# Will this change to a Trainium2 kernel pass its check?

The kernel runs 3 model parts in a row (pe, gru, lumina) on the 8 cores of one Trainium2 chip. It is written with Tile and Bass and kept as a source tree under src/, which a build step joins into one file. The check builds it, runs it in the instruction-level simulator with the race detector on, and compares the outputs with a reference. The source before the change passes.

## The change

~~~diff
--- a/src/common/lanes.py
+++ b/src/common/lanes.py
@@ -1,12 +1,13 @@
 from contextlib import contextmanager
-ENGINES = ("tensor", "vector", "scalar", "gpsimd")
+ENGINES = ("tensor", "vector", "scalar", "gpsimd", "sync")
 class Lanes:
     def __init__(self, kit, name):
         self.kit, self.name = kit, name
-        self.sems = {e: kit.tc.alloc_semaphore(f"{name}_{e}") for e in ENGINES}
+        self.sems = {e: kit.tc.alloc_semaphore(f"{name}_{e}") for e in ENGINES[:4]}
         self.count = dict.fromkeys(ENGINES, 0)
         self.seen = {(a, b): 0 for a in ENGINES for b in ENGINES}
         self.last, self.unmarked = {}, {e: set() for e in ENGINES}
+        self.extra = []
     @contextmanager
     def section(self):
         done = {}
@@ -15,6 +16,8 @@
             for tensor, marks in self.last.items():
                 for engine, n in marks.items():
                     done.setdefault((self.sems[engine], n), []).append(self.kit.arena.placed[tensor][:])
+            for key, tile in self.extra:
+                done.setdefault(key, []).append(tile[:])
             assert not any(self.unmarked.values()), f"unmarked at the end: {self.unmarked}"
     def _waits(self, engine, after):
         need = {}
@@ -52,6 +55,10 @@
     def pool(self, method, *args, after=(), mark=True, **kwargs):
         after = [*after, ("gpsimd", self.count["gpsimd"])]
         return self._emit("gpsimd", method, after, mark, (), args, kwargs)
+    def sp(self, method, *args, after=(), **kwargs):
+        for other, n in self._waits("sync", after):
+            self.kit.nc.sync.wait_ge(self.sems[other], n)
+        return getattr(self.kit.nc.sync, method)(*args, **kwargs)
     def group(self, out, pairs, after=(), **kwargs):
         pairs = list(pairs)
         for i, (lhsT, rhs) in enumerate(pairs):
--- a/src/common/stream.py
+++ b/src/common/stream.py
@@ -16,6 +16,15 @@
         with self.kit.tc.tile_critical(name=f"load{self.n}", done={(sem, 16): [tile[:]] for sem in sems}):
             for sem, (out, src) in zip(sems, pieces):
                 queue.dma_start(out=out, in_=src).then_inc(sem, 16)
+    def load_in(self, L, items, after):
+        n = 0
+        for tile, parts in items:
+            for part in parts:
+                for out, src in _pieces(*part):
+                    sem = self.ring[n]
+                    n += 1
+                    L.sp("dma_start", out=out, in_=src, after=after).then_inc(sem, 16)
+                    L.extra.append(((sem, 16), tile))
 def _pieces(out, src):
     if len(out.shape) < 3:
         return [(out, src)]
--- a/src/lumina/front.py
+++ b/src/lumina/front.py
@@ -3,7 +3,7 @@
 from src.common.warm import warm
 from src.gru import outputs as gru_outputs
 from src.gru.config import SEQ
-from src.lumina import attention, heads
+from src.lumina import attention, heads, load, modulate
 from src.lumina.config import DH, HEADS, KD, KX, OWN, SPLIT, T, TT
 class Front:
     def __init__(self, kit):
@@ -26,10 +26,13 @@
     kit.exchange.gather(lu.nall[:], kit.gru.n[:].rearrange("p k t -> p (k t)"), "R p c -> S p R c", hold=True)
 def run(kit):
     f = Front(kit)
+    gains, late = modulate.gains(f.L), load.late_weights(kit)
     with f.L.section():
         tail = gru_outputs.other_steps(f.L, kit, [f.psum[:, 3], f.psum[:, 4]])
         warm(f.L, f.psum[:, 5], kit.lumina.wqkv[:, 0, 0:512], 6)
+        gains()
         heads.shape_input(f)
+        kit.stream.load_in(f.L, late, [f.ready[0]])
         heads.project(f)
         heads.rotate_and_root(f)
         heads.norm_and_turn(f)
--- a/src/lumina/modulate.py
+++ b/src/lumina/modulate.py
@@ -1,33 +1,44 @@
-from src.common.matmul import accumulate
 from src.common.names import ACTF, ALU, BF, F32, P
 from src.lumina.config import KD, MOD_TILES, MODS
-def silu_of_condition(kit):
-    nc, lu, arena = kit.nc, kit.lumina, kit.arena
-    lu.cols.turn(nc, arena.bank("lu_modbank", [P, 1024], BF), kit.const.ident)
-    cond = lu.cols.cols_of("cond")
-    work = arena.tile("lu_silu", [P, 3, KD], F32)
-    a, b, s = (work[:, i, :] for i in range(3))
-    nc.vector.tensor_scalar_min(a, cond, 0.0)
-    nc.vector.tensor_scalar_max(b, cond, 0.0)
-    nc.scalar.activation(out=a, in_=a, func=ACTF.Exp)
-    nc.scalar.activation(out=b, in_=b, func=ACTF.Exp, scale=-1.0)
-    nc.vector.tensor_tensor(out=b, in0=a, in1=b, op=ALU.add)
-    nc.vector.reciprocal(b, b)
-    nc.vector.tensor_tensor(out=s, in0=a, in1=b, op=ALU.mult)
-    lu.silu = arena.tile("lu_silub", [P, KD], BF)
-    nc.vector.tensor_tensor(out=lu.silu[:], in0=s, in1=cond, op=ALU.mult)
-def modulate(kit):
-    nc, lu, arena = kit.nc, kit.lumina, kit.arena
-    bank = arena.bank("lu_modbank", [P, MOD_TILES], F32)
-    for m in range(MOD_TILES):
-        accumulate(kit, bank[:, m : m + 1], ((lu.wmod[:, k, P * m : P * m + P], lu.silu[:, k : k + 1]) for k in range(KD)))
-    own = arena.tile("lu_modown", [P, MOD_TILES], F32)
-    nc.vector.tensor_tensor(out=own[:], in0=bank[:], in1=lu.cols.cols_of("b_mod"), op=ALU.add)
-    lu.mods = arena.tile("lu_mods", [P, 8, MOD_TILES], F32)
-    kit.exchange.gather(lu.mods[:], own[:], "R p m -> S p R m")
-    lu.more = arena.tile("lu_more", [P, 2, KD], F32)
-    for i, m in enumerate((1, 4)):
-        nc.vector.tensor_scalar_add(lu.more[:, i, :], mod(kit, m), 1.0)
+class Modulation:
+    def __init__(self, kit, L):
+        arena = kit.arena
+        self.kit, self.L, self.m = kit, L, 0
+        self.work = arena.tile("lu_silu", [P, 3, KD], F32)
+        self.silu = arena.tile("lu_silub", [P, KD], BF)
+        self.own = arena.tile("lu_modown", [P, MOD_TILES], F32)
+    def silu_of_condition(self, bank, after):
+        L, cols = self.L, self.kit.lumina.cols
+        turned = L.turn(bank[:, : cols.n], cols.rows[:], after=after, mark=True)
+        read = L.dve("tensor_copy", out=cols.cols[:], in_=bank[:, : cols.n], after=[turned])
+        cond = cols.cols_of("cond")
+        a, b, s = (self.work[:, i, :] for i in range(3))
+        low = L.dve("tensor_scalar_min", a, cond, 0.0, after=[read])
+        high = L.dve("tensor_scalar_max", b, cond, 0.0)
+        low = L.act("activation", out=a, in_=a, func=ACTF.Exp, after=[low])
+        high = L.act("activation", out=b, in_=b, func=ACTF.Exp, scale=-1.0, after=[high])
+        mark = L.dve("tensor_tensor", out=b, in0=a, in1=b, op=ALU.add, after=[low, high])
+        mark = L.dve("reciprocal", b, b, after=[mark])
+        mark = L.dve("tensor_tensor", out=s, in0=a, in1=b, op=ALU.mult, after=[mark])
+        self.ready = L.dve("tensor_tensor", out=self.silu[:], in0=s, in1=cond, op=ALU.mult, after=[mark])
+        return read
+    def piece(self, bank, n, after):
+        w = self.kit.lumina.wmod
+        for m in range(self.m, self.m + n):
+            pairs = [(w[:, k, P * m : P * m + P], self.silu[:, k : k + 1]) for k in range(KD)]
+            self.mark = self.L.group(bank[:, m : m + 1], pairs, after=[self.ready, *after])
+        self.m += n
+    def finish(self, bank):
+        assert self.m == MOD_TILES
+        return self.L.dve("tensor_tensor", out=self.own[:], in0=bank, in1=self.kit.lumina.cols.cols_of("b_mod"), op=ALU.add, after=[self.mark])
+    def gather(self):
+        lu = self.kit.lumina
+        lu.mods = self.kit.arena.tile("lu_mods", [P, 8, MOD_TILES], F32)
+        self.kit.exchange.gather(lu.mods[:], self.own[:], "R p m -> S p R m")
+def gains(L):
+    lu = L.kit.lumina
+    lu.more = L.kit.arena.tile("lu_more", [P, 2, KD], F32)
+    return lambda: [L.dve("tensor_scalar_add", lu.more[:, i, :], mod(L.kit, m), 1.0) for i, m in enumerate((1, 4))]
 def mod(kit, m):
     assert 0 <= m < MODS
     return kit.lumina.mods[:].rearrange("p r i -> p (r i)")[:, KD * m : KD * m + KD]
--- a/src/lumina/plan.py
+++ b/src/lumina/plan.py
@@ -2,7 +2,7 @@
 from src.common.lay import lay, lay_banks
 from src.lumina.config import D, DH, FF, HEADS, KD, KF, KX, MOD_TILES, OWN, QKV, T
 BUFS = [
-    *lay(54 * KB, ("lu_wmod", KD * MOD_TILES * 128 * 2, "setup", "lu_mod")),
+    *lay(54 * KB, ("lu_wmod", KD * MOD_TILES * 128 * 2, "setup", "pe_attn")),
     *lay(
         86 * KB,
         ("lu_wqkv", KD * QKV * 2, "gru_drive", "lu_qkv"),
@@ -19,7 +19,7 @@
         ("lu_yT", KD * OWN * 2, "lu_out", "lu_out"),
         ("lu_mix", 8 * 2 * OWN * 2, "lu_qkv", "lu_swap"),
     ),
-    *lay(22 * KB, ("lu_wgu", KD * 2 * FF * 2, "gru_steps", "lu_ffn")),
+    *lay(22 * KB, ("lu_wgu", KD * 2 * FF * 2, "lu_enter", "lu_ffn")),
     *lay(
         196 * KB,
         ("lu_nall", 8 * KX * OWN * 2, "gru_drive", "lu_qkv"),
@@ -63,7 +63,6 @@
     *lay(189 * KB + 512, ("lu_sums", KD * OWN * 4, "lu_out", "lu_out")),
 ]
 BANKS = [
-    *lay_banks(2, ("lu_modbank", 1, "lu_mod", "lu_mod")),
     *lay_banks(0, ("lu_front", 8, "lu_qkv", "lu_attn")),
     *lay_banks(0, ("lu_back", 4, "lu_oproj", "lu_spread")),
     *lay_banks(0, ("lu_mlp", 5, "lu_ffn", "lu_ffn"), ("lu_mlp2", 3, "lu_ffn", "lu_ffn")),
--- a/src/memory.py
+++ b/src/memory.py
@@ -3,7 +3,7 @@
 from src.lumina import plan as lumina_plan
 from src.pe import plan as pe_plan
 STAGES = (
-    "setup pe_norm pe_qkv pe_attn lu_mod pe_swap pe_oproj pe_up pe_down pe_out gru_drive gru_steps gru_out "
+    "setup pe_norm pe_qkv pe_attn pe_swap pe_oproj pe_up pe_down pe_out gru_drive gru_steps gru_out "
     "lu_enter lu_qkv lu_attn lu_swap lu_oproj lu_spread lu_ffn lu_reduce lu_out"
 ).split()
 CONSTANTS = lay(
@@ -22,13 +22,13 @@
     ("pe_low", 2 * 8, "pe_norm", "pe_attn"),
     ("pe_inv", 2 * 16, "pe_norm", "pe_attn"),
     ("pe_bias", 3 * 4, "pe_norm", "pe_attn"),
-    ("lu_rows", 256, "setup", "lu_mod"),
-    ("lu_cols", 21 * 4, "setup", "lu_mod"),
-    ("lu_silu", 3 * 12 * 4, "setup", "lu_mod"),
-    ("lu_silub", 12 * 2, "setup", "lu_mod"),
-    ("lu_modown", 9 * 4, "lu_mod", "pe_swap"),
+    ("lu_rows", 256, "setup", "pe_attn"),
+    ("lu_cols", 21 * 4, "setup", "pe_attn"),
+    ("lu_silu", 3 * 12 * 4, "setup", "pe_attn"),
+    ("lu_silub", 12 * 2, "setup", "pe_attn"),
+    ("lu_modown", 9 * 4, "setup", "pe_swap"),
     ("lu_mods", 72 * 4, "setup", "lu_out"),
-    ("lu_more", 24 * 4, "lu_mod", "lu_out"),
+    ("lu_more", 24 * 4, "lu_enter", "lu_out"),
     ("lu_root", 2 * 24, "lu_qkv", "lu_qkv"),
     ("lu_trig", 2 * 2 * 32 * 2, "setup", "gru_steps"),
     ("lu_gains", 2 * 64 * 2, "setup", "gru_steps"),
--- a/src/pe/ffn.py
+++ b/src/pe/ffn.py
@@ -1,18 +1,31 @@
 from src.common.names import ACTF, ALU, P
 from src.pe.config import FF, KD, KF
+FIRST = 6
 def up(b):
     L, pe = b.L, b.kit.pe
     b.gelu = []
     part = FF // 4
     scaled = L.dve("tensor_tensor", out=pe.bias_down[:], in0=pe.cols.cols_of("b_down"), in1=pe.cols.cols_of("ls_m"), op=ALU.mult)
-    for m in range(KF):
+    slots = [b.banks.take() for _ in range(FIRST)]
+    for k in range(KD):
+        for m, (slot, bank, free) in enumerate(slots):
+            w, at = pe.wup[P * m // part], P * m % part
+            flags = dict(start=k == 0, stop=k == KD - 1, after=[b.h2_ready[k], *free], mark=k == KD - 1)
+            mark = L.pe("matmul", bank, lhsT=w[:, k, at : at + P], rhs=b.h2[:, k, :], **flags)
+            if k == KD - 1:
+                _gelu(b, m, slot, bank, mark)
+    for m in range(FIRST, KF):
         w, at = pe.wup[P * m // part], P * m % part
         slot, bank, free = b.banks.take()
-        mark = L.group(bank, ((w[:, k, at : at + P], b.h2[:, k, :]) for k in range(KD)), after=[*b.h2_ready, *free])
-        b.gelu.append(L.act("activation", out=b.hid[:, m], in_=bank, func=ACTF.Gelu_apprx_tanh, bias=pe.cols.col("b_up", m), after=[mark]))
-        b.banks.give(slot, b.gelu[-1])
-        if m < KD:
-            b.shifted = L.dve("tensor_scalar", out=pe.x1[:, m], in0=pe.x1[:, m], scalar1=pe.bias_down[:, m : m + 1], scalar2=None, op0=ALU.add, after=[scaled])
+        mark = L.group(bank, ((w[:, k, at : at + P], b.h2[:, k, :]) for k in range(KD)), after=free)
+        _gelu(b, m, slot, bank, mark)
+        if m - FIRST < KD:
+            x1 = pe.x1[:, m - FIRST]
+            b.shifted = L.dve("tensor_scalar", out=x1, in0=x1, scalar1=pe.bias_down[:, m - FIRST : m - FIRST + 1], scalar2=None, op0=ALU.add, after=[scaled])
+def _gelu(b, m, slot, bank, mark):
+    bias = b.kit.pe.cols.col("b_up", m)
+    b.gelu.append(b.L.act("activation", out=b.hid[:, m], in_=bank, func=ACTF.Gelu_apprx_tanh, bias=bias, after=[mark]))
+    b.banks.give(slot, b.gelu[-1])
 def down(b):
     L, pe = b.L, b.kit.pe
     part = KF // 8
--- a/src/pe/finish.py
+++ b/src/pe/finish.py
@@ -17,14 +17,13 @@
         self.free = [self.L.dve("tensor_copy", out=out, in_=self.bank[:HALF, :512], after=[mark])]
 def send(kit):
     pe = kit.pe
-    out = kit.outs[0][:, :].rearrange("(t s j) f -> s t j f", s=8, j=SPAN)
-    for t in range(TILES):
-        half, at = divmod(t * SPAN, HALF)
-        kit.nc.sync.dma_start(out=out[0, t], in_=pe.ytok[at : at + SPAN, half])
     pe.sent = ToRank0(kit, "pe", [2, HALF, D], "a p f -> p a f")
     pe.sent.send(pe.ytok[:])
 def store(kit):
     out = kit.outs[0][:, :].rearrange("(t s j) f -> s t j f", s=8, j=SPAN)
+    for t in range(TILES):
+        half, at = divmod(t * SPAN, HALF)
+        kit.nc.gpsimd.dma_start(out=out[0, t], in_=kit.pe.ytok[at : at + SPAN, half])
     def write(queue, parts):
         rows = parts.rearrange("s a (t j) f -> s (a t) j f", j=SPAN)
         for t in range(TILES):
--- a/src/pe/front.py
+++ b/src/pe/front.py
@@ -1,10 +1,12 @@
 from src.common.lanes import Lanes, Ring
 from src.common.names import BF, F32, P
+from src.lumina.modulate import Modulation
 from src.pe import attention, norm, qkv
 from src.pe.config import CHUNKS, D, HEADS, KD, SPAN, T, TILES
 UNITS = attention.UNITS
 EARLY = 1
 AHEAD = ((4, 3, 3, 3, 3), (3, 3, 3, 2, 2), (3, 3, 3, 2, 2), (2, 2, 1, 1, 1), (1, 1, 1, 1, 1), (0,) * 5)
+MOD_UNITS = (1, 2, 3)
 class Front:
     def __init__(self, kit):
         arena, pe = kit.arena, kit.pe
@@ -29,6 +31,8 @@
         self.smax = Ring([self.psum[:, 6], self.psum[:, 7]])
         self.free = {bank: [] for bank in range(8)}
         self.stats, self.evac = {}, {}
+        self.mod = Modulation(kit, self.L)
+        self.modbank = self.psum[:, 4, 300:309]
         self.projected, self.ready = {}, {}
         self.reduced, self.joined, self.row, self.exp, self.mixed, self.divided = {}, {}, {}, {}, {}, {}
     def bf16(self, bank):
@@ -45,11 +49,13 @@
         qkv.fold_norm(f)
         qkv.fill_rows(f)
         qkv.trig_tables(f)
+        f.free[4] = [f.mod.silu_of_condition(f.bf16(4), f.free[4])]
         todo = _maxima(f)
         _project(f, 0, turn=(2, 3, 4, 5), stats=(4, 5))
         _project(f, 1, turn=(6, 7, 8, 9), stats=(6, 7, 8, 9))
         _project(f, 2, todo=todo)
         _attend(f, todo)
+    return f.mod
 def _project(f, c, turn=(), todo=None, stats=()):
     turn = list(turn)
     for t in stats[::2]:
@@ -103,10 +109,14 @@
                 next(todo)
             if pair == 1 and u > 1 and u % HEADS:
                 attention.store(f, u - 2)
+            if u in MOD_UNITS and pair == 0:
+                f.mod.piece(f.modbank, 3, f.free[4])
             if u and pair >= 1:
                 attention.mix(f, u - 1, pair - 1)
         if u:
             attention.divide(f, u - 1)
+        if u == MOD_UNITS[-1]:
+            f.free[4] = [f.mod.finish(f.modbank)]
     for i in range(attention.unit(last)[4]):
         attention.mix(f, last, i)
     attention.divide(f, last)
--- a/src/pe/outproj.py
+++ b/src/pe/outproj.py
@@ -26,17 +26,11 @@
 def second_norm(b):
     L, pe = b.L, b.kit.pe
     centered, root = b.norm.center(2)
+    rstd = b.norm.rstd(1)
     b.h2_ready = []
-    half = KD // 2
-    gained = [L.dve("tensor_scalar_mul", b.c[:, k], b.c[:, k], pe.cols.col("g_m", k), after=[*centered, b.norm.squared]) for k in range(KD)]
-    for i in range(2):
-        here = slice(half * i, half * i + half)
-        mark = L.dve("tensor_tensor", out=b.c[:, here], in0=b.c[:, here], in1=b.norm.rstd(half), op=ALU.mult, after=[root, *gained])
-        for k in range(half * i, half * i + half):
-            bias = pe.cols.col("b_m", k)
-            if k % 4:
-                done = L.act("activation", out=b.h2[:, k], in_=b.c[:, k], func=ACTF.Identity, bias=bias, after=[mark])
-            else:
-                done = L.dve("tensor_scalar_add", b.h2[:, k], b.c[:, k], bias, after=[mark])
-            b.h2_ready.append(done)
+    for k in range(KD):
+        gain, bias = pe.cols.col("g_m", k), pe.cols.col("b_m", k)
+        c = b.c[:, k]
+        mark = L.dve("scalar_tensor_tensor", out=c, in0=c, scalar=gain, in1=rstd[:, 0], op0=ALU.mult, op1=ALU.mult, after=[root, *centered, b.norm.squared])
+        b.h2_ready.append(L.act("activation", out=b.h2[:, k], in_=c, func=ACTF.Identity, bias=bias, after=[mark]))
 
--- a/src/pe/qkv.py
+++ b/src/pe/qkv.py
@@ -25,7 +25,7 @@
 def join_bias(f):
     L, cols = f.L, f.kit.pe.cols
     bank = f.bf16(4)
-    turned = L.turn(bank[:, : cols.n], cols.rows[:], mark=True)
+    turned = L.turn(bank[:, : cols.n], cols.rows[:], after=f.free[4], mark=True)
     mark = L.dve("tensor_copy", out=cols.cols[:], in_=bank[:, : cols.n], after=[turned])
     for i, name in enumerate(("b_q", "b_k", "b_v")):
         done = L.dve("tensor_tensor", out=f.bias[:, i : i + 1], in0=f.psum[:, 5, i : i + 1], in1=cols.col(name), op=ALU.add, after=[mark, *f.free[5]])
--- a/src/schedule.py
+++ b/src/schedule.py
@@ -7,7 +7,6 @@
 from src.lumina import front as lu_front
 from src.lumina import load as lu_load
 from src.lumina import mlp as lu_mlp
-from src.lumina import modulate as lu_modulate
 from src.lumina import rope as lu_rope
 from src.pe import back as pe_back
 from src.pe import finish as pe_finish
@@ -29,15 +28,15 @@
     lu_load.small_loads(kit)
     kit.stream.load(lu_load.mod_weights(kit))
     kit.stream.load(pe_load.early_weights(kit))
-    pe_front.run(kit)
+    mod = pe_front.run(kit)
     kit.stream.load(pe_load.own_rows(kit, pid))
     kit.stream.load(pe_load.late_weights(kit))
     pe_outproj.swap(kit)
     pe_norm.own_residual(kit)
     gru_load.small_loads(kit)
     gru_drive.first_state(kit)
-    lu_modulate.silu_of_condition(kit)
-    lu_modulate.modulate(kit)
+    mod.gather()
+    kit.tc.no_sync_barrier()
     lu_load.trig_loads(kit)
     lu_rope.tables(kit)
     kit.stream.load(pe_load.up_weights(kit, "pe_wup2", 2))
@@ -47,7 +46,6 @@
     kit.stream.load(lu_load.early_weights(kit), depth=4)
     gru_run.run(kit)
     pe_finish.send(kit)
-    kit.stream.load(lu_load.late_weights(kit), depth=4)
 def lumina_layer(kit):
     lu_front.gather(kit)
     kit.tc.no_sync_barrier()
~~~

## Review

The diff gives Lanes a fifth engine name, sync, with no semaphore of its own, an extra list for the done map, and a method sp. The first question is how section, _waits, _emit and group use count, seen, last and sems, and whether the key in extra fits the done map.

~~~text
$ cat -n src/common/lanes.py | sed -n '1,80p'
1	from contextlib import contextmanager
2	ENGINES = ("tensor", "vector", "scalar", "gpsimd")
3	class Lanes:
4	    def __init__(self, kit, name):
5	        self.kit, self.name = kit, name
6	        self.sems = {e: kit.tc.alloc_semaphore(f"{name}_{e}") for e in ENGINES}
7	        self.count = dict.fromkeys(ENGINES, 0)
8	        self.seen = {(a, b): 0 for a in ENGINES for b in ENGINES}
9	        self.last, self.unmarked = {}, {e: set() for e in ENGINES}
10	    @contextmanager
11	    def section(self):
12	        done = {}
13	        with self.kit.tc.tile_critical(name=self.name, done=done):
14	            yield self
15	            for tensor, marks in self.last.items():
16	                for engine, n in marks.items():
17	                    done.setdefault((self.sems[engine], n), []).append(self.kit.arena.placed[tensor][:])
18	            assert not any(self.unmarked.values()), f"unmarked at the end: {self.unmarked}"
19	    def _waits(self, engine, after):
20	        need = {}
21	        for other, n in after:
22	            if n > self.seen[engine, other]:
23	                need[other] = max(n, need.get(other, 0))
24	        for other, n in need.items():
25	            self.seen[engine, other] = n
26	        return list(need.items())
27	    def _emit(self, engine, method, after, mark, operands, args, kwargs):
28	        waits = self._waits(engine, after)
29	        issuer = getattr(self.kit.nc, engine)
30	        attach = 0 if engine == "tensor" else 1
31	        for other, n in waits[attach:]:
32	            issuer.wait_ge(self.sems[other], n)
33	        ins = getattr(issuer, method)(*args, **kwargs)
34	        for other, n in waits[:attach]:
35	            ins.wait_op(self.sems[other], n, "sem-ge")
36	        names = self.unmarked[engine]
37	        names.update(ap.tensor.name for ap in (*args, *kwargs.values(), *operands) if hasattr(ap, "tensor"))
38	        if not mark:
39	            return None
40	        ins.then_inc(self.sems[engine], 1)
41	        self.count[engine] += 1
42	        for name in names:
43	            self.last.setdefault(name, {})[engine] = self.count[engine]
44	        names.clear()
45	        return (engine, self.count[engine])
46	    def pe(self, method, *args, after=(), mark=False, **kwargs):
47	        return self._emit("tensor", method, after, mark, (), args, kwargs)
48	    def dve(self, method, *args, after=(), mark=True, **kwargs):
49	        return self._emit("vector", method, after, mark, (), args, kwargs)
50	    def act(self, method, *args, after=(), mark=True, **kwargs):
51	        return self._emit("scalar", method, after, mark, (), args, kwargs)
52	    def pool(self, method, *args, after=(), mark=True, **kwargs):
53	        after = [*after, ("gpsimd", self.count["gpsimd"])]
54	        return self._emit("gpsimd", method, after, mark, (), args, kwargs)
55	    def group(self, out, pairs, after=(), **kwargs):
56	        pairs = list(pairs)
57	        for i, (lhsT, rhs) in enumerate(pairs):
58	            last = i == len(pairs) - 1
59	            mark = self.pe("matmul", out, lhsT=lhsT, rhs=rhs, start=i == 0, stop=last, after=after if i == 0 else (), mark=last, **kwargs)
60	        return mark
61	    def turn(self, out, in_, after=(), mark=False):
62	        rows, base = in_.shape[0], in_.base_partition()
63	        ident = self.kit.const.ident[base : base + rows, base : base + rows]
64	        return self.pe("transpose", out=out, in_=in_, identity=ident, after=after, mark=mark)
65	class Ring:
66	    def __init__(self, bufs, free=None):
67	        self.bufs = bufs
68	        self.free = free or [[] for _ in bufs]
69	        self.at = -1
70	    def take(self):
71	        self.at = (self.at + 1) % len(self.bufs)
72	        return self.at, self.bufs[self.at], self.free[self.at]
73	    def give(self, at, *marks):
74	        self.free[at] = list(marks)
~~~

Section puts each tensor's last mark per engine into done, keyed by semaphore and count, and _waits skips marks already seen; extra keyed by ring semaphore and 16 fits that map. The diff starts load_in after f.ready[0], beside heads.shape_input. What does f.ready[0] mark, and which tiles are read before it?

~~~text
$ cat -n src/lumina/heads.py | sed -n '1,60p'
1	from src.common.names import ACTF, ALU, BF, P
2	from src.common.norms import inverse_root
3	from src.gru.config import SEQ
4	from src.lumina.config import DH, EPS, HEADS, KD, KX, T, TT
5	from src.lumina.modulate import mod
6	QK = 2 * HEADS * DH
7	def shape_input(f):
8	    L, lu = f.L, f.kit.lumina
9	    nall = lu.nall[:].rearrange("p r (k i j) -> p k r i j", k=KX, j=SEQ)
10	    gain, shift = lu.more[:, 0, :], mod(f.kit, 0)
11	    f.ready = []
12	    for i in range(KD):
13	        out = f.hT[:, i].rearrange("p (i r j) -> p r i j", r=8, j=SEQ)
14	        g, s = gain[:, i : i + 1], shift[:, i : i + 1]
15	        if i % 3 == 2:
16	            done = L.act("activation", out=out, in_=nall[:, i % KX], func=ACTF.Identity, bias=s, scale=g)
17	        else:
18	            done = L.dve("tensor_scalar", out=out, in0=nall[:, i % KX], scalar1=g, scalar2=s, op0=ALU.mult, op1=ALU.add)
19	        f.ready.append(done)
20	def project(f):
21	    L, w = f.L, f.kit.lumina.wqkv
22	    f.projected = {}
23	    for k in range(KD):
24	        for t in range(TT):
25	            here = f.hT[:, k, P * t : P * t + P]
26	            flags = dict(start=k == 0, stop=k == KD - 1, after=[f.ready[k]], mark=k == KD - 1)
27	            f.projected[t, "qk"] = L.pe("matmul", f.psum[:, t, :QK], lhsT=here, rhs=w[:, k, :QK], **flags)
28	            f.projected[t, "v"] = L.pe("matmul", f.psum[:, (2, 7)[t], : QK // 2], lhsT=here, rhs=w[:, k, QK:], **flags)
29	def _views(f, t):
30	    return f.psum[:, t, :QK].rearrange("p (q h e) -> p q h e", q=2, h=HEADS), f.square[:, t], f.unit[:, t], f.root[:, t], f.crossed[:, t]
31	def squares(f, t, after):
32	    L = f.L
33	    qk, square, _, root, _ = _views(f, t)
34	    for q in range(2):
35	        for h in range(HEADS):
36	            mark = L.act("activation", out=square[:, q, h], in_=qk[:, q, h], func=ACTF.Square, accum_out=root[:, q, h : h + 1], after=[f.projected[t, "qk"], *after])
37	    f.rooted[t] = inverse_root(L, root, root, EPS, 1.0 / DH, [mark])
38	    f.values = L.act("copy", out=f.v[:, t], in_=f.psum[:, (2, 7)[t], : QK // 2], after=[f.projected[t, "v"]])
39	    return mark
40	def rotate(f, t, after):
41	    L, lu = f.L, f.kit.lumina
42	    qk, _, unit, _, crossed = _views(f, t)
43	    ready = [f.projected[t, "qk"], *after]
44	    table = lu.straight[:, t].rearrange("p q i two -> p q (i two)")[:, :, None, :].to_broadcast([P, 2, HEADS, DH])
45	    straight = L.dve("tensor_tensor", out=unit, in0=qk, in1=table, op=ALU.mult, after=ready)
46	    pairs = qk.rearrange("p q h (i two) -> p q h i two", two=2)
47	    out = crossed.rearrange("p q h (i two) -> p q h i two", two=2)
48	    for two in range(2):
49	        table = lu.crossed[:, t, :, None, :, two].to_broadcast([P, 2, HEADS, DH // 2])
50	        mark = L.dve("tensor_tensor", out=out[:, :, :, :, two], in0=pairs[:, :, :, :, 1 - two], in1=table, op=ALU.mult, after=ready)
51	    f.rotated[t] = L.dve("tensor_tensor", out=unit, in0=unit, in1=crossed, op=ALU.add, after=[straight, mark])
52	    return mark
53	def rotate_and_root(f):
54	    f.rotated, f.rooted = {}, {}
55	    first = squares(f, 0, [])
56	    second = rotate(f, 1, [])
57	    rotate(f, 0, [first])
58	    squares(f, 1, [second])
59	def norm_and_turn(f):
60	    L = f.L
~~~

The lanes lines answered how done is filled. The diff also moves the late_weights call into front.run; which tiles, parts and piece counts does the function in the lumina load module produce, and are the sources already-loaded or plain inputs?

~~~text
$ cat -n src/lumina/load.py | sed -n '1,70p'
1	from src.common.columns import Columns
2	from src.common.names import BF, P
3	from src.common.stream import whole
4	from src.lumina.config import D, DH, FF, KD, KF, MOD_TILES, QKV, SPLIT, T
5	def small_loads(kit):
6	    ins = kit.ins
7	    vectors = [("cond", ins["lumina_cond"][0, :]), ("b_mod", ins["lumina_b_mod"])]
8	    kit.lumina.cols = Columns(kit.nc, kit.arena, kit.nc.gpsimd, "lu_rows", "lu_cols", vectors)
9	def trig_loads(kit):
10	    nc, ins, lu, arena = kit.nc, kit.ins, kit.lumina, kit.arena
11	    lu.trig = arena.tile("lu_trig", [P, 2, T // P, DH // 2], BF)
12	    lu.gains = arena.tile("lu_gains", [P, 2, DH], BF)
13	    for i, name in enumerate(("cos", "sin")):
14	        nc.gpsimd.dma_start(out=lu.trig[:, i], in_=ins[f"lumina_{name}"][:, :].rearrange("(t p) i -> p t i", p=P))
15	    for i, name in enumerate(("g_qn", "g_kn")):
16	        nc.gpsimd.dma_start(out=lu.gains[:, i], in_=ins[f"lumina_{name}"][:].partition_broadcast(P))
17	def mod_weights(kit):
18	    lu = kit.lumina
19	    lu.wmod = kit.arena.tile("lu_wmod", [P, KD, MOD_TILES * P], BF)
20	    return [whole(lu.wmod, kit.ins["lumina_w_mod"][:, :].rearrange("(k p) n -> p k n", p=P))]
21	def early_weights(kit):
22	    ins, lu, arena = kit.ins, kit.lumina, kit.arena
23	    out = []
24	    lu.wqkv = arena.tile("lu_wqkv", [P, KD, QKV], BF)
25	    srcs = [ins[f"lumina_w_{w}"][:, :].rearrange("(k p) n -> p k n", p=P) for w in "qkv"]
26	    n = QKV // 3
27	    out.append((lu.wqkv, [(lu.wqkv[:, :, n * i : n * i + n], src) for i, src in enumerate(srcs)]))
28	    rows = ins["lumina_w_o"][:, :].rearrange("(r a p) n -> p (r a) n", a=2, p=SPLIT)
29	    lu.wo = [arena.tile("lu_wo", [SPLIT, 8, D], BF, i, 2) for i in range(2)]
30	    out += [whole(tile, rows[:, 8 * i : 8 * i + 8]) for i, tile in enumerate(lu.wo)]
31	    lu.wdown = arena.tile("lu_wdown", [P, KF, D], BF)
32	    out.append(whole(lu.wdown, ins["lumina_w_down"][:, :].rearrange("(k p) n -> p k n", p=P)))
33	    return out
34	def late_weights(kit):
35	    ins, lu = kit.ins, kit.lumina
36	    lu.wgu = kit.arena.tile("lu_wgu", [P, KD, 2, FF], BF)
37	    srcs = [ins[f"lumina_w_{w}"][:, :].rearrange("(k p) n -> p k n", p=P) for w in ("gate", "up")]
38	    return [(lu.wgu, [(lu.wgu[:, :, i], src) for i, src in enumerate(srcs)])]
~~~

f.ready[0] is the vector mark of i=0, lines 13 to 19. The scalar op of i=2 at line 16 reads lu_more with no after, while the diff now writes lu_more on vector inside the section. Sources of late_weights are kernel inputs, two parts. How are ring semaphores reused by load?

~~~text
$ cat -n src/common/stream.py | sed -n '1,50p'
1	from src.common.names import nbytes
2	PIECE = 4096
3	class Stream:
4	    def __init__(self, kit, queue, depth):
5	        self.kit, self.queue, self.n = kit, queue, 0
6	        self.ring = [kit.tc.alloc_semaphore(f"stream{i}") for i in range(depth)]
7	    def load(self, items, queue=None, depth=None):
8	        ring = self.ring[:depth]
9	        for tile, parts in items:
10	            pieces = [piece for part in parts for piece in _pieces(*part)]
11	            for first in range(0, len(pieces), len(ring)):
12	                self._start(tile, pieces[first : first + len(ring)], queue or self.queue, ring)
13	    def _start(self, tile, pieces, queue, ring):
14	        sems = [ring[(self.n + i) % len(ring)] for i in range(len(pieces))]
15	        self.n += len(pieces)
16	        with self.kit.tc.tile_critical(name=f"load{self.n}", done={(sem, 16): [tile[:]] for sem in sems}):
17	            for sem, (out, src) in zip(sems, pieces):
18	                queue.dma_start(out=out, in_=src).then_inc(sem, 16)
19	def _pieces(out, src):
20	    if len(out.shape) < 3:
21	        return [(out, src)]
22	    _, k, n = out.shape
23	    row = n * nbytes(out.dtype)
24	    if k * row <= PIECE:
25	        return [(out, src)]
26	    step = max(1, PIECE // row)
27	    return [(out[:, i : min(i + step, k)], src[:, i : min(i + step, k)]) for i in range(0, k, step)]
28	def whole(tile, src):
29	    return tile, [(tile[:], src)]
~~~

The heads lines left open whether something ahead on the scalar engine covers line 16. Hazards so far: lu_more read by scalar, lu_wgu bytes, ring counts, order on sync. What does front.run emit ahead of shape_input, and what surrounds it?

~~~text
$ cat -n src/lumina/front.py | sed -n '1,60p'
1	from src.common.lanes import Lanes
2	from src.common.names import BF, F32, P
3	from src.common.warm import warm
4	from src.gru import outputs as gru_outputs
5	from src.gru.config import SEQ
6	from src.lumina import attention, heads
7	from src.lumina.config import DH, HEADS, KD, KX, OWN, SPLIT, T, TT
8	class Front:
9	    def __init__(self, kit):
10	        arena, lu = kit.arena, kit.lumina
11	        self.kit, self.L = kit, Lanes(kit, "lumina")
12	        self.psum = arena.bank("lu_front", [P, 8, 512], F32)
13	        self.hT = arena.tile("lu_hT", [P, KD, T], BF)
14	        shape = [P, TT, 2, HEADS, DH]
15	        self.square, self.unit, self.crossed = (arena.tile(f"lu_{n}", shape, F32) for n in ("square", "unit", "crossed2"))
16	        self.qk = arena.tile("lu_qk", shape, BF)
17	        self.root = arena.tile("lu_root", [P, TT, 2, HEADS], F32)
18	        self.v = arena.tile("lu_v", [P, TT, HEADS * DH], BF)
19	        self.qkT = arena.tile("lu_qkT", [DH, 2, HEADS, T], BF)
20	        self.p, self.pT = (arena.tile(f"lu_{n}", [P, HEADS, TT, T], BF) for n in ("p", "pT"))
21	        self.small = arena.tile("lu_small", [P, HEADS, 2, TT], F32)
22	        lu.mix = arena.tile("lu_mix", [SPLIT, 8, 2, OWN], BF)
23	def gather(kit):
24	    lu = kit.lumina
25	    lu.nall = kit.arena.tile("lu_nall", [P, 8, KX * OWN], BF)
26	    kit.exchange.gather(lu.nall[:], kit.gru.n[:].rearrange("p k t -> p (k t)"), "R p c -> S p R c", hold=True)
27	def run(kit):
28	    f = Front(kit)
29	    with f.L.section():
30	        tail = gru_outputs.other_steps(f.L, kit, [f.psum[:, 3], f.psum[:, 4]])
31	        warm(f.L, f.psum[:, 5], kit.lumina.wqkv[:, 0, 0:512], 6)
32	        heads.shape_input(f)
33	        heads.project(f)
34	        heads.rotate_and_root(f)
35	        heads.norm_and_turn(f)
36	        attention.attend(f, tail)
37	        assert SEQ * 2 == OWN
~~~

The lumina load lines show late_weights allocating lu_wgu; the diff calls gains(L) before the section and the closure inside. Is there ordering that Tile adds inside a tile_critical, or is each instruction there ordered by its own waits, and which library lines say so?

~~~text
$ grep -rnE critical docs
(library or docs, not printed)
~~~

The grep pointed at lines 118 to 140 of 02-tile.md: a section body is raw Bass and Tile adds no waits between the instructions of one body. Line 31 of front.py is warm, and other_steps is called at line 30. Which rules hold for done, semaphores used by more sections, and entry waits?

~~~text
$ cat -n docs/trainium-docs/programming-models/02-tile.md | sed -n '114,172p'
(library or docs, not printed)
~~~

stream.py numbers ring slots from a running n at line 14, while load_in begins at ring[0]. Scalar at heads.py line 16 is still open. The diff keeps the other_steps call from front.py line 30 ahead of gains: does it emit scalar work at once, and with which waits?

~~~text
$ cat -n src/gru/outputs.py | sed -n '1,60p'
1	from src.common.names import ALU, BF, ENG, F32, P
2	from src.common.norms import ColumnNorm
3	from src.common.rank0 import ToRank0
4	from src.gru.config import D, KD, LAST, ROWS, SEQ, STEPS
5	from src.gru.drive import tokens
6	from src.lumina.config import EPS
7	FIRST = ROWS - LAST
8	def _project(L, gru, bank, rows, after):
9	    n = rows.stop - rows.start
10	    out = bank[:, : KD * n].rearrange("p (m t) -> p m t", t=n)
11	    for m in range(KD):
12	        pairs = [(gru.wo[:, k, P * m : P * m + P], gru.trail[:, k].rearrange("p i j -> p (i j)")[:, rows]) for k in range(KD)]
13	        mark = L.group(out[:, m], pairs, after=after)
14	    return out, mark
15	def last_steps(g):
16	    L, gru = g.L, g.kit.gru
17	    at, bank, free = g.products.take()
18	    out, mark = _project(L, gru, bank, slice(FIRST, ROWS), [g.ready, *free])
19	    g.done = L.dve("tensor_tensor", out=gru.yT[:, :, FIRST:], in0=out, in1=g.shifted[:], op=ALU.add, after=[mark, g.based])
20	def norm(g):
21	    L, arena, gru = g.L, g.kit.arena, g.kit.gru
22	    L.act("preload_act_table_set", "natural_log_exp_and_others", mark=False)
23	    shape = [P, KD, LAST]
24	    c, sq, gru.n = arena.tile("lu_c0", shape, F32), arena.tile("lu_sq0", shape, BF), arena.tile("lu_n0", shape, BF)
25	    stat = arena.tile("lu_stat0", [P, 2, LAST], F32)
26	    x = gru.yT[:, :, FIRST:]
27	    column = ColumnNorm(L, x, x, c[:], sq[:], g.psum[:, 7, : 2 * LAST].rearrange("p (i t) -> p i t", i=2), stat[:], EPS)
28	    for i in range(KD):
29	        column.add(i, [g.done])
30	    centered, root = column.center(1)
31	    L.dve("tensor_tensor", out=gru.n[:], in0=c[:], in1=column.rstd(KD), op=ALU.mult, after=[*centered, root])
32	def other_steps(L, kit, banks):
33	    gru = kit.gru
34	    gru.ytok = kit.arena.tile("gru_ytok", [ROWS, D], BF)
35	    out, mark = _project(L, gru, banks[0], slice(0, FIRST), [])
36	    for k in range(KD):
37	        x = tokens(kit, k)[:, :FIRST]
38	        mark = L.dve("scalar_tensor_tensor", out=gru.yT[:, k, :FIRST], in0=out[:, k], scalar=gru.cols.col("b_o", k), in1=x, op0=ALU.add, op1=ALU.add, after=[mark])
39	    rows = banks[1].bitcast(BF)
40	    for k in range(KD):
41	        turned = L.turn(rows[:ROWS, P * k : P * k + P], gru.yT[:, k, :], after=[mark], mark=k == KD - 1)
42	    return L.act("copy", out=gru.ytok[:], in_=rows[:ROWS, :D], after=[turned])
43	def send_and_store(kit):
44	    gru = kit.gru
45	    out = kit.outs[1][:, :].rearrange("(t s j) f -> s t j f", s=8, j=SEQ)
46	    for t in range(STEPS):
47	        kit.nc.sync.dma_start(out=out[0, t], in_=gru.ytok[SEQ * t : SEQ * t + SEQ, :])
48	    def write(queue, parts):
49	        for t in range(STEPS):
50	            queue.dma_start(out=out[1:8, t].rearrange("s j f -> j s f"), in_=parts[:, SEQ * t : SEQ * t + SEQ].rearrange("s j f -> j s f"))
51	    to = ToRank0(kit, "gru", [ROWS, D], "p f -> p f")
52	    to.send(gru.ytok[:])
53	    to.store(ENG.Pool, write)
~~~

heads.py and front.py leave the call order of the schedule unseen. The diff drops the modulate stage and moves the late load. What stands in schedule.py between the first Lumina loads and the Lumina layer, and which depth does the stream have?

~~~text
$ cat -n src/schedule.py | sed -n '1,75p'
1	from src.gru import drive as gru_drive
2	from src.gru import load as gru_load
3	from src.gru import outputs as gru_outputs
4	from src.gru import run as gru_run
5	from src.lumina import back as lu_back
6	from src.lumina import finish as lu_finish
7	from src.lumina import front as lu_front
8	from src.lumina import load as lu_load
9	from src.lumina import mlp as lu_mlp
10	from src.lumina import modulate as lu_modulate
11	from src.lumina import rope as lu_rope
12	from src.pe import back as pe_back
13	from src.pe import finish as pe_finish
14	from src.pe import front as pe_front
15	from src.pe import load as pe_load
16	from src.pe import norm as pe_norm
17	from src.pe import outproj as pe_outproj
18	from src.pe import qkv as pe_qkv
19	def run(kit):
20	    pe_layer(kit)
21	    gru_layer(kit)
22	    lumina_layer(kit)
23	def pe_layer(kit):
24	    nc, pe = kit.nc, kit.pe
25	    pid = nc.sync.partition_id()
26	    pe_load.first_loads(kit)
27	    kit.stream.load(pe_load.first_weights(kit))
28	    pe_qkv.wide_trig(kit)
29	    lu_load.small_loads(kit)
30	    kit.stream.load(lu_load.mod_weights(kit))
31	    kit.stream.load(pe_load.early_weights(kit))
32	    pe_front.run(kit)
33	    kit.stream.load(pe_load.own_rows(kit, pid))
34	    kit.stream.load(pe_load.late_weights(kit))
35	    pe_outproj.swap(kit)
36	    pe_norm.own_residual(kit)
37	    gru_load.small_loads(kit)
38	    gru_drive.first_state(kit)
39	    lu_modulate.silu_of_condition(kit)
40	    lu_modulate.modulate(kit)
41	    lu_load.trig_loads(kit)
42	    lu_rope.tables(kit)
43	    kit.stream.load(pe_load.up_weights(kit, "pe_wup2", 2))
44	    pe_back.run(kit)
45	def gru_layer(kit):
46	    kit.stream.load(gru_load.weights(kit))
47	    kit.stream.load(lu_load.early_weights(kit), depth=4)
48	    gru_run.run(kit)
49	    pe_finish.send(kit)
50	    kit.stream.load(lu_load.late_weights(kit), depth=4)
51	def lumina_layer(kit):
52	    lu_front.gather(kit)
53	    kit.tc.no_sync_barrier()
54	    pe_finish.store(kit)
55	    lu_front.run(kit)
56	    lu_back.swap(kit)
57	    lu_back.run(kit)
58	    lu_back.gather(kit)
59	    kit.tc.no_sync_barrier()
60	    gru_outputs.send_and_store(kit)
61	    mlp = lu_mlp.Mlp(kit)
62	    mlp.first_half()
63	    mlp.scatter(0)
64	    mlp.second_half()
65	    mlp.scatter(1)
66	    lu_finish.run(kit)
67	    lu_finish.send_and_store(kit)
~~~

outputs.py line 42 emits one scalar copy after turned, a mark taken before gains, so it cannot cover lu_more. The schedule showed the order but not the ring depth. The diff also puts modbank into psum[:, 4, 300:309]; who writes and reads bank 4 around units 1 to 3, and with which waits?

~~~text
$ cat -n src/pe/front.py | sed -n '38,115p'
38	    qkv.head_tiles(f)
39	    with f.L.section():
40	        f.L.act("preload_act_table_set", "natural_log_exp_and_others", mark=False)
41	        norm.rows(f, (0, 1))
42	        norm.turn(f, 0)
43	        norm.turn(f, 1)
44	        norm.rows(f, (2, 3))
45	        qkv.fold_norm(f)
46	        qkv.fill_rows(f)
47	        qkv.trig_tables(f)
48	        todo = _maxima(f)
49	        _project(f, 0, turn=(2, 3, 4, 5), stats=(4, 5))
50	        _project(f, 1, turn=(6, 7, 8, 9), stats=(6, 7, 8, 9))
51	        _project(f, 2, todo=todo)
52	        _attend(f, todo)
53	def _project(f, c, turn=(), todo=None, stats=()):
54	    turn = list(turn)
55	    for t in stats[::2]:
56	        norm.rows(f, (t, t + 1))
57	    def between(n=2):
58	        if turn:
59	            norm.turn(f, turn.pop(0))
60	        for _ in range(n if todo else 0):
61	            next(todo)
62	    at, n = CHUNKS[c]
63	    for i in range(2):
64	        qkv.project(f, i, c)
65	        if (i, c) == (0, 0):
66	            qkv.join_bias(f)
67	        qkv.store_raw(f, i, c)
68	        between()
69	    for i in range(2):
70	        qkv.rotate(f, i, c)
71	        for t in range(n // P // 2):
72	            qkv.values(f, c, n // P // 2 * i + t)
73	            between(1 if n == 512 else 2)
74	    qkv.store_values(f, c)
75	    while turn:
76	        norm.turn(f, turn.pop(0))
77	def _maxima(f):
78	    for u in range(EARLY):
79	        for j in range(2):
80	            for i in range(4):
81	                yield attention.scores_max(f, u, i, j)
82	    late = None
83	    for u, (c, _) in enumerate(UNITS):
84	        for n, (i, j) in enumerate((i, j) for i in range(CHUNKS[c][1] // P) for j in range(2 if u < EARLY else 0, 3)):
85	            if n == 3 and late is not None:
86	                yield attention.place_max(f, late)
87	                late = None
88	            yield attention.scores_max(f, u, i, j)
89	        attention.join_max(f, u)
90	        late = u
91	    yield attention.place_max(f, late)
92	    while True:
93	        yield None
94	def _attend(f, todo):
95	    f.scores = Ring([f.psum[:, 0:2], f.psum[:, 2:4]], [f.turn.free[0] + f.turn.free[1], f.free[2] + f.free[3]])
96	    last = len(UNITS) - 1
97	    for u in range(last + 1):
98	        while u not in f.row:
99	            next(todo)
100	        for pair in range(TILES // 2):
101	            attention.scores(f, u, pair)
102	            for _ in range(AHEAD[u][pair]):
103	                next(todo)
104	            if pair == 1 and u > 1 and u % HEADS:
105	                attention.store(f, u - 2)
106	            if u and pair >= 1:
107	                attention.mix(f, u - 1, pair - 1)
108	        if u:
109	            attention.divide(f, u - 1)
110	    for i in range(attention.unit(last)[4]):
111	        attention.mix(f, last, i)
112	    attention.divide(f, last)
113	    attention.store(f, last)
~~~

The Tile page, lines 145 to 170, settled that sections count from entry, that ring semaphores may be shared, and that body order is the kernel's own. Which lines size the ring, name lu_more or lu.more, and use bank 4 or the free table in src?

~~~text
$ grep -rnE 'Stream\(|lu\.more|lu_more|free\[|bf16\(|psum\[:, 4|^FF|FF =|FF,|race_det' src
src/main.py:19:        kit.stream = Stream(kit, nc.sync, depth=16)
src/pe/config.py:2:T, D, DH, FF = 1280, 1024, 64, 4096
src/pe/front.py:28:        self.turn = Ring([self.bf16(0), self.bf16(1)])
src/pe/front.py:34:    def bf16(self, bank):
src/pe/front.py:95:    f.scores = Ring([f.psum[:, 0:2], f.psum[:, 2:4]], [f.turn.free[0] + f.turn.free[1], f.free[2] + f.free[3]])
src/pe/plan.py:3:from src.pe.config import D, FF, KD, KF, OWN, T, TILES
src/pe/plan.py:6:    *lay(22 * KB, ("pe_wup", KD * FF, "setup", "pe_up")),
src/pe/plan.py:7:    *lay(54 * KB, ("pe_wup2", KD * FF, "pe_swap", "pe_up")),
src/pe/attention.py:24:    row = f.bf16(5)
src/pe/attention.py:26:        turned = L.turn(row[64:65, P * i : P * i + P], f.low[:, u % 2, i : i + 1], after=[f.joined[u], *f.free[5]], mark=i == tiles - 1)
src/pe/attention.py:28:    f.free[5] = [f.row[u]]
src/pe/attention.py:45:    done.append(f.L.group(f.psum[:, 4, 65 * i : 65 * i + 65], pairs, after=[f.exp[u], f.ready[2, 2], *f.free[4]]))
src/pe/attention.py:49:    bank = f.psum[:, 4, : 65 * tiles].rearrange("p (t e) -> p t e", e=65)
src/pe/attention.py:55:    f.free[4] = [f.divided[u]]
src/pe/attention.py:60:    bank = f.bf16(5)
src/pe/attention.py:62:        mark = L.turn(bank[:, P * i : P * i + P], f.mixn[:, c % 2, i, :], after=[f.divided[u - 1], f.divided[u], *f.free[5]], mark=i == tiles - 1)
src/pe/attention.py:65:    f.free[5] = [L.act("activation", out=out, in_=src, func=ACTF.Identity, bias=f.bias[:, 2:3], after=[mark])]
src/pe/ffn.py:2:from src.pe.config import FF, KD, KF
src/pe/load.py:5:from src.pe.config import D, FF, HALF, KD, KF, SPAN, TILES, VECTORS
src/pe/qkv.py:24:    f.free[5] = [mark]
src/pe/qkv.py:27:    bank = f.bf16(4)
src/pe/qkv.py:31:        done = L.dve("tensor_tensor", out=f.bias[:, i : i + 1], in0=f.psum[:, 5, i : i + 1], in1=cols.col(name), op=ALU.add, after=[mark, *f.free[5]])
src/pe/qkv.py:32:    f.free[4], f.free[5] = [mark], [done]
src/pe/qkv.py:50:            f.free[(6, 2)[i] + bank] = [f.trig]
src/pe/qkv.py:51:    f.smax.free = [f.free[6], f.free[7]]
src/pe/qkv.py:57:    f.projected[i] = f.L.group(bank[:, :n], pairs, after=[*tiles, f.weights[i], *f.free[2 + i]])
src/pe/qkv.py:62:    f.free[2 + i] = [done]
src/pe/qkv.py:67:    (raw,) = f.free[2 + i]
src/pe/qkv.py:70:    bank = f.psum[:, 4]
src/pe/qkv.py:71:    mark = L.pe("matmul", bank[:, :n], lhsT=f.kit.const.turn[:], rhs=f.raw[:, i, cols], start=True, stop=True, after=[raw, *f.free[4]], mark=True)
src/pe/qkv.py:74:    f.free[4] = [b]
src/pe/qkv.py:84:    f.values = L.group(f.psum[:, 5, P * i : P * i + P], pairs, after=[f.evac[t], f.weights[2], *f.free[5]])
src/pe/qkv.py:90:    f.free[5] = [done]
src/common/lanes.py:72:        return self.at, self.bufs[self.at], self.free[self.at]
src/common/lanes.py:74:        self.free[at] = list(marks)
src/memory.py:31:    ("lu_more", 24 * 4, "lu_mod", "lu_out"),
src/lumina/config.py:9:FF = 512
src/lumina/mlp.py:19:            warm(L, psum[:, 4], lu.wdown[:, 0, 0:512], 8)
src/lumina/front.py:30:        tail = gru_outputs.other_steps(f.L, kit, [f.psum[:, 3], f.psum[:, 4]])
src/lumina/modulate.py:28:    lu.more = arena.tile("lu_more", [P, 2, KD], F32)
(46 lines in all)
~~~

The schedule lines put other work between mods and the Lumina front. The diff places lu_more in the constants from lu_enter to lu_out, lu_modown from setup to pe_swap and lu_wgu from lu_enter. How are stages turned into placements in memory.py, and does a reader get an assertion on overlap?

~~~text
$ cat -n src/memory.py | sed -n '1,75p'
1	from src.common.lay import lay
2	from src.gru import plan as gru_plan
3	from src.lumina import plan as lumina_plan
4	from src.pe import plan as pe_plan
5	STAGES = (
6	    "setup pe_norm pe_qkv pe_attn lu_mod pe_swap pe_oproj pe_up pe_down pe_out gru_drive gru_steps gru_out "
7	    "lu_enter lu_qkv lu_attn lu_swap lu_oproj lu_spread lu_ffn lu_reduce lu_out"
8	).split()
9	CONSTANTS = lay(
10	    0,
11	    ("ident", 256, "setup", "lu_out"),
12	    ("ones", 256, "setup", "lu_out"),
13	    ("turn", 256, "setup", "lu_out"),
14	    ("eps", 8, "setup", "lu_out"),
15	    ("pe_cols", 84 * 4, "pe_norm", "pe_down"),
16	    ("pe_rows", 256, "setup", "pe_norm"),
17	    ("pe_first", 2 * 8 * 2, "setup", "pe_norm"),
18	    ("pe_trig", 2 * 10 * 32 * 2, "setup", "setup"),
19	    ("pe_stats", 10 * 64, "setup", "pe_norm"),
20	    ("pe_bias_o", 8 * 4, "pe_oproj", "pe_up"),
21	    ("pe_bias_down", 8 * 4, "pe_oproj", "pe_up"),
22	    ("pe_low", 2 * 8, "pe_norm", "pe_attn"),
23	    ("pe_inv", 2 * 16, "pe_norm", "pe_attn"),
24	    ("pe_bias", 3 * 4, "pe_norm", "pe_attn"),
25	    ("lu_rows", 256, "setup", "lu_mod"),
26	    ("lu_cols", 21 * 4, "setup", "lu_mod"),
27	    ("lu_silu", 3 * 12 * 4, "setup", "lu_mod"),
28	    ("lu_silub", 12 * 2, "setup", "lu_mod"),
29	    ("lu_modown", 9 * 4, "lu_mod", "pe_swap"),
30	    ("lu_mods", 72 * 4, "setup", "lu_out"),
31	    ("lu_more", 24 * 4, "lu_mod", "lu_out"),
32	    ("lu_root", 2 * 24, "lu_qkv", "lu_qkv"),
33	    ("lu_trig", 2 * 2 * 32 * 2, "setup", "gru_steps"),
34	    ("lu_gains", 2 * 64 * 2, "setup", "gru_steps"),
35	)
36	BUFS = [*CONSTANTS, *pe_plan.BUFS, *gru_plan.BUFS, *lumina_plan.BUFS]
37	BANKS = [*pe_plan.BANKS, *gru_plan.BANKS, *lumina_plan.BANKS]
~~~

memory.py shows stages and sizes, but no assertion in the printed lines; final placement stays open. stream has depth 16 (main.py line 19); with FF 512 a row is 1024 bytes, step 4, KD 12 gives 3 pieces, 6 for two parts. Bank 4 mix uses 65 columns per tile. lu_more decides: how does the check end for the scalar read?

## Verdict

1. The change writes lu_more by gains(), two vector operations inside the Lumina section. Before, the writes stood outside it and Tile ordered them before the body's reads.
2. Tile adds no waits between the instructions of a body. shape_input (heads.py 13-19) passes no after. For i=2, 5, 8 and 11 the scalar engine reads lu.more as scale.
3. Earlier scalar work in this section is the copy at outputs.py 42, waiting for turned. That mark follows the vector marks of other_steps, all taken before gains(); _waits (lanes.py 19-26) adds nothing for an empty after. Nothing orders the vector write before the scalar read. Vector likely finishes first in time, so values may be right, but the race detector likely reports it. This weighs most and likely fires.
4. load_in: sync waits for f.ready[0], a vector mark after gains. It needs 6 of 16 ring semaphores, and section counts start from entry, so shared semaphores are closed. Its bytes at 22 KB now start at lu_enter; the other tenants there were not fully read: open, light.
5. modbank is columns 300 to 308 of bank 4. attention.py 45 writes 65 columns per tile; piece waits for free[4] and finish replaces it. The tile count per unit was not read: open, light.
6. pe/ffn.py, second_norm, the gpsimd store and the moved gather were not opened on both sides: open, weighed lower than step 3.

Forecast: data race.

## The check

~~~text
tile_stack_pe_gru_lumina.py: 45 modules, 1797 lines
E   concourse.bass_interp.WorkerRaceCondition: Worker process crashed during simulation: 2 (exit code 1), 3 (exit code 1), 4 (exit code 1), 5 (exit code 1), 6 (exit code 1), 7 (exit code 1), 8 (exit code 1)
E   Worker 2 raised bass_rust.RaceCondition: Single-core race (core 1)
E   READ(lu_more_4791) without proper synchronization with prior op WRITE(lu_more_4791) which is DVE instruction #267, but this READ is only synchronized with DVE instructions through #265.
E   Prior Instruction I-4852 : DVE TensorScalarPtr wait:S[DMAHOSTGEN3_88]>=16 out=[dt.float32@lu_more_4791_set:[[24, 128], [1, 12]]] in=[dt.float32@lu_mods_1571_set+12:[[72, 128], [1, 12]], 1] op0=AluOpType.add reverse0=False op1=AluOpType.bypass reverse1=False apply_transpose=False is_tensor_scalar_addr=False is_scalar_tensor_tensor=False is_tensor_tensor_scan=False negate_second_output=False  update:S[lumina_vector]++1 layer=timed_kernel
E   Current Instruction I-4854 : DVE TensorScalarPtr wait:S[DMAHOSTGEN3_88]>=32 out=[dt.bfloat16@lu_hT_4779_set:[[3072, 128], [16, 8], [128, 2], [1, 16]]] in=[dt.bfloat16@lu_nall_4121_set:[[1536, 128], [192, 8], [1, 32]], dt.float32@lu_more_4791_set:[[24, 128], [1, 1]], dt.float32@lu_mods_1571_set:[[72, 128], [1, 1]]] op0=AluOpType.mult reverse0=False op1=AluOpType.add reverse1=False apply_transpose=False is_tensor_scalar_addr=False is_scalar_tensor_tensor=False is_tensor_tensor_scan=False negate_second_output=False  update:S[lumina_vector]++1 layer=timed_kernel
E   Prior WRITE AP: PhysicalAccessPattern(ap=[[24, 128], [1, 12]], offset=0, dtype=dt.float32, dynamic_ap_info=None, memref='lu_more_4791', memsetref='lu_more_4791_set', shape_register=None, bass_ap=None)
E   Current READ AP: PhysicalAccessPattern(ap=[[24, 128], [1, 1]], offset=0, dtype=dt.float32, dynamic_ap_info=None, memref='lu_more_4791', memsetref='lu_more_4791_set', shape_register=None, bass_ap=None)
E   Shadow view of prior WRITE:1838
E   Shadow view of current READ:1882
E   Prior Instruction Traceback:
E     File "test_sim_stack_pe_gru_lumina.py", line 1161, in test_tile_stack_pe_gru_lumina
E       _rtest()
E     File "test_sim_stack_pe_gru_lumina.py", line 867, in test_tile_stack_pe_gru_lumina
E       _ret = tile_stack_pe_gru_lumina_kernel(tc, ins, outs)
E     File "src/main.py:20, in tile_stack_pe_gru_lumina_kernel
E       schedule__run(kit)
E     File "src/schedule.py:21, in schedule__run
E       schedule__lumina_layer(kit)
E     File "src/schedule.py:53, in schedule__lumina_layer
E       lumina_front__run(kit)
E     File "src/lumina/front.py:33, in lumina_front__run
E       gains()
E     File "src/lumina/modulate.py:41, in <lambda>
E       return lambda: [L.dve("tensor_scalar_add", lu.more[:, i, :], lumina_modulate__mod(L.kit, m), 1.0) for i, m in enumerate((1, 4))]
E     File "src/common/lanes.py:52, in dve
E       return self._emit("vector", method, after, mark, (), args, kwargs)
E     File "src/common/lanes.py:36, in _emit
E       ins = getattr(issuer, method)(*args, **kwargs)
E   Current Instruction Traceback:
E     File "test_sim_stack_pe_gru_lumina.py", line 1161, in test_tile_stack_pe_gru_lumina
E       _rtest()
E     File "test_sim_stack_pe_gru_lumina.py", line 867, in test_tile_stack_pe_gru_lumina
E       _ret = tile_stack_pe_gru_lumina_kernel(tc, ins, outs)
E     File "src/main.py:20, in tile_stack_pe_gru_lumina_kernel
E       schedule__run(kit)
E     File "src/schedule.py:21, in schedule__run
E       schedule__lumina_layer(kit)
E     File "src/schedule.py:53, in schedule__lumina_layer
E       lumina_front__run(kit)
E     File "src/lumina/front.py:34, in lumina_front__run
...
E     File "src/common/lanes.py:36, in _emit
E       ins = getattr(issuer, method)(*args, **kwargs)
E   caused by RuntimeError: in instruction I-4854: OpDebugInfo(OpDebugInfoData { op_name: None, tensorizer_id: None, filename: Some("tile_stack_pe_gru_lumina.py"), lineno: Some(456), bass_funcname: Some("common_lanes__Lanes._emit"), kernel_name: Some("test_tile_stack_pe_gru_lumina:timed_kernel"), 
E   (The other workers' errors are in this exception's `raised`, and on stderr.)
1 failed
~~~

## Finding the cause

The message names the write of lu_more by gains, vector instruction 267, and a vector read in shape_input synchronized through 265. The verdict had named the scalar read; this is the vector one of the same missing wait. Who else reads lu.more, calls shape_input, or calls gains?

~~~text
$ grep -rnE '\.more|shape_input|gains\(|modulate' src
src/pe/front.py:3:from src.lumina.modulate import Modulation
src/lumina/front.py:6:from src.lumina import attention, heads, load, modulate
src/lumina/front.py:29:    gains, late = modulate.gains(f.L), load.late_weights(kit)
src/lumina/front.py:33:        gains()
src/lumina/front.py:34:        heads.shape_input(f)
src/lumina/modulate.py:38:def gains(L):
src/lumina/modulate.py:40:    lu.more = L.kit.arena.tile("lu_more", [P, 2, KD], F32)
src/lumina/modulate.py:41:    return lambda: [L.dve("tensor_scalar_add", lu.more[:, i, :], mod(L.kit, m), 1.0) for i, m in enumerate((1, 4))]
src/lumina/finish.py:7:from src.lumina.modulate import mod
src/lumina/back.py:7:from src.lumina.modulate import mod
src/lumina/back.py:37:        gained = L.dve("tensor_tensor", out=c[:], in0=c[:], in1=lu.more[:, 1, :, None].to_broadcast(shape), op=ALU.mult, after=[*centered, norm.squared])
src/lumina/heads.py:5:from src.lumina.modulate import mod
src/lumina/heads.py:7:def shape_input(f):
src/lumina/heads.py:10:    gain, shift = lu.more[:, 0, :], mod(f.kit, 0)
~~~

The grep over src showed shape_input called at front.py line 34, gains at line 33, and lu.more read at heads.py line 10 and back.py line 37. The back.py read was not opened; its section is likely ordered through the done map. Does waiting on the marks of gains in shape_input cure the check's race?

The race detector names READ(lu_more) on vector, instruction I-4854 from shape_input (front.py line 34), against WRITE(lu_more), I-4852 from gains() (front.py line 33, modulate.py line 41), vector instruction 267; the read is synchronized only through 265. The change moved the two tensor_scalar_add into the section. Tile adds no waits between instructions of a section body, not even within one engine. gains() returns the two vector marks, but front.py drops them, and shape_input (heads.py lines 15 to 19) passes no after to dve or act, so _waits adds nothing. The scalar reads at i % 3 == 2 lack the same wait. Before the change, lu_more was written outside the section, where Tile ordered it for the body's readers.

~~~diff
--- a/src/lumina/front.py
+++ b/src/lumina/front.py
@@ -30,8 +30,7 @@
     with f.L.section():
         tail = gru_outputs.other_steps(f.L, kit, [f.psum[:, 3], f.psum[:, 4]])
         warm(f.L, f.psum[:, 5], kit.lumina.wqkv[:, 0, 0:512], 6)
-        gains()
-        heads.shape_input(f)
+        heads.shape_input(f, gains())
         kit.stream.load_in(f.L, late, [f.ready[0]])
         heads.project(f)
         heads.rotate_and_root(f)
--- a/src/lumina/heads.py
+++ b/src/lumina/heads.py
@@ -4,7 +4,7 @@
 from src.lumina.config import DH, EPS, HEADS, KD, KX, T, TT
 from src.lumina.modulate import mod
 QK = 2 * HEADS * DH
-def shape_input(f):
+def shape_input(f, gained):
     L, lu = f.L, f.kit.lumina
     nall = lu.nall[:].rearrange("p r (k i j) -> p k r i j", k=KX, j=SEQ)
     gain, shift = lu.more[:, 0, :], mod(f.kit, 0)
@@ -13,9 +13,9 @@
         out = f.hT[:, i].rearrange("p (i r j) -> p r i j", r=8, j=SEQ)
         g, s = gain[:, i : i + 1], shift[:, i : i + 1]
         if i % 3 == 2:
-            done = L.act("activation", out=out, in_=nall[:, i % KX], func=ACTF.Identity, bias=s, scale=g)
+            done = L.act("activation", out=out, in_=nall[:, i % KX], func=ACTF.Identity, bias=s, scale=g, after=gained)
         else:
-            done = L.dve("tensor_scalar", out=out, in0=nall[:, i % KX], scalar1=g, scalar2=s, op0=ALU.mult, op1=ALU.add)
+            done = L.dve("tensor_scalar", out=out, in0=nall[:, i % KX], scalar1=g, scalar2=s, op0=ALU.mult, op1=ALU.add, after=gained)
         f.ready.append(done)
 def project(f):
     L, w = f.L, f.kit.lumina.wqkv
~~~

The first vector read and the first scalar read of lu_more then wait for the lumina vector count of the second gain, and later reads on both engines follow in order. The race on lu_more should be gone and the check likely passes; the hazards left open in the verdict, such as the moved load of lu_wgu, could still show.

~~~text
tile_stack_pe_gru_lumina.py: 45 modules, 1796 lines
Relative error of output 0 in the simulator: 2.964e-03
Relative error of output 1 in the simulator: 3.948e-03
Relative error of output 2 in the simulator: 4.400e-03
1 passed
~~~

The fix was run again with one part left out at a time (lines of the changed kernel):
- src/lumina/front.py:33: needed; without it: E   TypeError: lumina_heads__shape_input() missing 1 required positional argument: 'gained'
- src/lumina/heads.py:7: needed; without it: E   TypeError: lumina_heads__shape_input() takes 1 positional argument but 2 were given
- src/lumina/heads.py:16: needed; without it: E   concourse.bass_interp.WorkerRaceCondition: Worker process crashed during simulation: 1 (exit code 1), 2 (exit code 1), 4 (exit code 1), 5 (exit code 1), 6 (exit code 1), 7 (exit code 1)
- src/lumina/heads.py:18: needed; without it: E   concourse.bass_interp.WorkerRaceCondition: Worker process crashed during simulation: 2 (exit code 1), 3 (exit code 1), 6 (exit code 1), 7 (exit code 1), 8 (exit code 1)

## Why

The change moved the two vector writes of lu_more, made by gains() in src/lumina/modulate.py, into the section of src/lumina/front.py, and the marks they return were dropped. shape_input in src/lumina/heads.py read lu_more on vector and scalar with no after, and 02-tile.md says that Tile puts no waits between the instructions of a tile_critical body. The run raised RaceCondition on a vector read: the write was DVE instruction 267, the read was synchronized only through 265. With after=gained at both calls the check passed; leaving it out at either line 16 (scalar) or line 18 (vector) ended in WorkerRaceCondition.

In these runs, lu_more written inside the section raced when readers there lacked a wait on the gains marks, while writing it before the section, or inside with those waits on both engines, passed.

Read before the verdict: src/common/lanes.py:1-80, src/lumina/heads.py:1-60, src/lumina/load.py:1-70, src/common/stream.py:1-50, src/lumina/front.py:1-60, docs/trainium-docs/programming-models/02-tile.md:114-172, src/gru/outputs.py:1-60, src/schedule.py:1-75, src/pe/front.py:38-115, src/memory.py:1-75.
